# Will this change to a Trainium2 kernel pass its check?

The kernel runs 3 model parts in a row (fnetb, mingru, cerebras) on the 8 cores of one Trainium2 chip. It is written with Tile and Bass and kept as a source tree under src/, which a build step joins into one file. The check builds it, runs it in the instruction-level simulator with the race detector on, and compares the outputs with a reference. The source before the change passes.

## The change

~~~diff
--- a/src/cerebras/mix.py
+++ b/src/cerebras/mix.py
@@ -16,8 +16,7 @@
             for s in (2 * half, 2 * half + 1):
                 lhsT, rhs = mem["values"][:, q, 128 * s : 128 * s + 128], mem["weights_t"][:, s, 4 * q : 4 * q + 4]
                 ins = c.PE.matmul(out[:, 4 * q : 4 * q + 4], lhsT=lhsT, rhs=rhs, start=False, stop=q == 47 and s == 3, skip_group_check=True)
-    c.marks["mixed"] = c.pe, c.pe.by(ins)
-    wait(c.DVE, *c.pe.now)
+    wait(c.DVE, c.pe, c.pe.by(ins))
     v = c.dve.by(c.DVE.tensor_copy(mem["mix_t"][:], out[:, 0:192]))
     c.holds(c.pe, *c.names("new_v", "spread", "values", "weights_t"), out)
     c.holds(c.dve, mem["mix_t"], out)
@@ -28,5 +27,6 @@
     wait(c.POOL, *c.links.ends.now)
     wait(c.POOL, c.dve, mixed)
     c.links.gather(c.links.mix, mem["all_mix"][:], mem["mix_t"][:], settle=False)
+    c.marks["mix sent"] = c.links.cast.now
     c.holds(c.pool, mem["mix_t"], mem["all_mix"])
 
--- a/src/cerebras/out.py
+++ b/src/cerebras/out.py
@@ -23,10 +23,10 @@
     wait(c.DVE, c.pe, summed)
     c.DVE.tensor_copy(x[:, 0:96].bitcast(BF), out)
     v = c.dve.by(c.DVE.bn_stats(x[:, 96:102], out))
-    c.marks["summed"] = c.dve, v
     c.dve.by(c.DVE.tensor_copy(mem["x_own"][:], out))
     wait(c.POOL, c.dve, v)
     c.links.gather(c.links.x, mem["all_x"][:], x[:])
+    c.marks["x sent"] = c.links.cast.now
     c.holds(c.dve, x, mem["x_own"], c.bank[0])
     c.holds(c.pool, x, mem["all_x"])
 
--- a/src/common/stream.py
+++ b/src/common/stream.py
@@ -1,12 +1,12 @@
 from src.common.arena import REGION
 from src.common.tick import Tick, wait, waits
 UNIT, UNITS, DEPTH = 1536, REGION["ring"][1] // 1536, 6
-RUN, SHORT = 1536, 512
+RUN = 1536
 PART = 2048
-def cut(out, source, most):
+def cut(out, source):
     shape = out.shape
     n, d = (1, shape[1]) if len(shape) == 2 else shape[1:]
-    run = most if 2 * d > most else None
+    run = RUN if 2 * d > RUN else None
     if len(shape) == 2:
         k = -(-2 * d // PART)
         return [(out[:, i * d // k : (i + 1) * d // k], source[:, i * d // k : (i + 1) * d // k], run) for i in range(k)]
@@ -22,7 +22,7 @@
     def __init__(self, core):
         self.core, self.ticks = core, [Tick(core.tc, f"load{i}") for i in range(DEPTH)]
         self.rows, self.loads, self.by_name, self.next, self.head, self.issued = [], [], {}, 0, 0, 0
-        self.flown, self.run = [], RUN
+        self.flown = []
         self.placed = {}
     def list(self, rows):
         for row in rows:
@@ -37,8 +37,6 @@
             self.rows.append(load)
             self.loads.append(load)
             self.by_name[name] = load
-    def cut_at(self, run):
-        self.run = run
     def pump(self):
         while self.next < len(self.rows) and self.write(self.rows[self.next]):
             self.next += 1
@@ -59,7 +57,7 @@
         return True
     def fly(self, out, source, tensor, free):
         c, raised = self.core, []
-        for to, piece, run in cut(out, source, self.run):
+        for to, piece, run in cut(out, source):
             tick = self.ticks[len(self.flown) % DEPTH]
             if len(self.flown) >= DEPTH:
                 wait(c.SP, *self.flown[-DEPTH])
--- a/src/plan.py
+++ b/src/plan.py
@@ -1,7 +1,6 @@
 from src.cerebras import config as cerebras_config
 from src.cerebras import plan as cerebras
 from src.common import columns, consts, shared
-from src.common.stream import RUN, SHORT
 from src.common.tick import wait
 from src.fnetb import config as fnetb_config
 from src.fnetb import plan as fnetb
@@ -27,6 +26,6 @@
     rows = [lambda: wait(core.SP, *core.table[2].now), *tables, *early_rows, *(row for pair in zip(first, small) for row in pair), *first[len(small) :]]
     rows += [*gates[1:], *keys(2, 4), *y, *o, *keys(4, 7), *gated[:2], *early(0, 2), *keys(7, 10), *gated[2:], *gated_down, *early(2, 8)]
     rows += [*keys(10, 16), *later(8, 10), *heads[:6], *later(10, 12), *heads[6:], *later(12, 16), *dense[:4]]
-    rows += [("mixed",), lambda: core.stream.cut_at(SHORT), *dense[4:7], ("summed",), *dense[7:9], lambda: core.stream.cut_at(RUN), *dense[9:]]
+    rows += [("mix sent",), *dense[4:5], ("x sent",), *dense[5:]]
     core.stream.list(rows)
 
~~~

## Review

The diff renames the marks "mixed" and "summed" to "mix sent" and "x sent", records both from c.links.cast.now, and drops cut_at. Starting from those names: which lines of src/ set, read or wait on marks, cut_at, SHORT and cast?

~~~text
$ grep -rnE 'marks|cut_at|SHORT|\bcast\b|"mixed"|"summed"|stream\.run' src
src/schedule.py:136:    wait(c.POOL, *c.links.cast.now)
src/common/core.py:23:        self.marks = {}
src/common/stream.py:4:RUN, SHORT = 1536, 512
src/common/stream.py:40:    def cut_at(self, run):
src/common/stream.py:53:            if row[0] in c.marks:
src/common/stream.py:54:                wait(c.SP, *c.marks[row[0]])
src/common/stream.py:55:            return row[0] in c.marks
src/common/exchange.py:20:        self.sent, self.lent, self.cast, self.read = (tick(n) for n in ("sent", "lent", "cast", "read"))
src/common/exchange.py:38:        G.remote_dma_broadcast_einops(theirs, mine, arrived.sem, self.cast.sem, repeat=pattern)
src/common/exchange.py:39:        self.cast.arrives(G.remote_dma_broadcast_local_sem_inc)
src/common/exchange.py:42:            wait(G, *self.cast.now)
src/common/exchange.py:46:        G.remote_dma_broadcast_einops(theirs, mine, arrived.sem, self.cast.sem, rearrange="R p (S f) -> S p R f")
src/common/exchange.py:47:        self.cast.arrives(G.remote_dma_broadcast_local_sem_inc)
src/common/exchange.py:49:        wait(G, *self.cast.now)
src/fnetb/tokens.py:14:    c, out, v, ready = core, core.mem["mixed"], core.pe.n, []
src/fnetb/plan.py:5:    "angles": ("values", 14336, (128, 8, 512), BF), "x_rows": ("values", LATER, (128, 768), BF), "mixed": ("values", LATER + 3072, (128, 3, 512), BF),
src/fnetb/columns.py:8:        terms.append((mem["mixed"][:, i // 2, at : at + 128], rhs, ready[i // 2]))
src/fnetb/columns.py:12:    c.holds(c.pe, mem["mixed"])
src/plan.py:4:from src.common.stream import RUN, SHORT
src/plan.py:30:    rows += [("mixed",), lambda: core.stream.cut_at(SHORT), *dense[4:7], ("summed",), *dense[7:9], lambda: core.stream.cut_at(RUN), *dense[9:]]
src/cerebras/mix.py:19:    c.marks["mixed"] = c.pe, c.pe.by(ins)
src/cerebras/out.py:26:    c.marks["summed"] = c.dve, v
~~~

The grep listed one reader of marks, src/common/stream.py:53-55, setters at mix.py:19 and out.py:26, and cast used in exchange.py:20-49 and schedule.py:136. From those lines: how does the stream handle a mark, the ring head and the load semaphores?

~~~text
$ cat -n src/common/stream.py | sed -n '1,80p'
1	from src.common.arena import REGION
2	from src.common.tick import Tick, wait, waits
3	UNIT, UNITS, DEPTH = 1536, REGION["ring"][1] // 1536, 6
4	RUN, SHORT = 1536, 512
5	PART = 2048
6	def cut(out, source, most):
7	    shape = out.shape
8	    n, d = (1, shape[1]) if len(shape) == 2 else shape[1:]
9	    run = most if 2 * d > most else None
10	    if len(shape) == 2:
11	        k = -(-2 * d // PART)
12	        return [(out[:, i * d // k : (i + 1) * d // k], source[:, i * d // k : (i + 1) * d // k], run) for i in range(k)]
13	    if run:
14	        return [(out[:, i, :], source[:, i, :], run) for i in range(n)]
15	    step = -(-n // -(-2 * n * d // PART))
16	    return [(out[:, i : min(i + step, n), :], source[:, i : min(i + step, n), :], None) for i in range(0, n, step)]
17	class Load:
18	    def __init__(self, name, source, shape, units, at):
19	        self.name, self.source, self.shape, self.units, self.at = name, source, shape, units, at
20	        self.tensor, self.landed, self.freed = None, [], None
21	class Stream:
22	    def __init__(self, core):
23	        self.core, self.ticks = core, [Tick(core.tc, f"load{i}") for i in range(DEPTH)]
24	        self.rows, self.loads, self.by_name, self.next, self.head, self.issued = [], [], {}, 0, 0, 0
25	        self.flown, self.run = [], RUN
26	        self.placed = {}
27	    def list(self, rows):
28	        for row in rows:
29	            if callable(row) or len(row) != 4:
30	                self.rows.append(row)
31	                continue
32	            name, source, shape, units = row
33	            if self.head % UNITS + units > UNITS:
34	                self.head += UNITS - self.head % UNITS
35	            load = Load(name, source, shape, units, self.head)
36	            self.head += units
37	            self.rows.append(load)
38	            self.loads.append(load)
39	            self.by_name[name] = load
40	    def cut_at(self, run):
41	        self.run = run
42	    def pump(self):
43	        while self.next < len(self.rows) and self.write(self.rows[self.next]):
44	            self.next += 1
45	    def write(self, row):
46	        c = self.core
47	        if isinstance(row, Load):
48	            return self.ring_load(row)
49	        if callable(row):
50	            row()
51	            return True
52	        if len(row) == 1:
53	            if row[0] in c.marks:
54	                wait(c.SP, *c.marks[row[0]])
55	            return row[0] in c.marks
56	        if row[4] not in c.free:
57	            return False
58	        self.placed[row[0]] = self.fly(row[3], row[1], row[2], c.free[row[4]])
59	        return True
60	    def fly(self, out, source, tensor, free):
61	        c, raised = self.core, []
62	        for to, piece, run in cut(out, source, self.run):
63	            tick = self.ticks[len(self.flown) % DEPTH]
64	            if len(self.flown) >= DEPTH:
65	                wait(c.SP, *self.flown[-DEPTH])
66	            waits(c.SP, free)
67	            self.flown.append((tick, tick.by(c.SP.dma_start(out=to, in_=piece, max_dma_last_dim=run), 16)))
68	            raised.append(self.flown[-1])
69	            c.holds(tick, tensor)
70	        return raised
71	    def ring_load(self, load):
72	        c, i = self.core, self.issued
73	        over = [x for x in self.loads[:i] if x.at < load.at + load.units - UNITS and x.at + x.units > load.at - UNITS]
74	        if any(x.freed is None for x in over):
75	            return False
76	        load.tensor = c.mem.place(load.name, "ring", load.at % UNITS * UNIT, load.shape)
77	        load.landed = self.fly(load.tensor[:], load.source, load.tensor, [(c.pe, max(x.freed for x in over))] if over else [])
78	        self.issued += 1
79	        return True
80	    def use(self, *names):
~~~

The first grep pointed to src/common/exchange.py, where cast is raised by the broadcasts at lines 38 and 46. Which counts does gather with settle=False leave in cast, and does POOL wait on them?

~~~text
$ cat -n src/common/exchange.py | sed -n '1,75p'
1	from concourse.libnrt import PhysicalAddress
2	from concourse.replica_groups import get_dma_mask_from_physical, logical_to_physical_core_id
3	from src.common.tick import Tick, wait
4	ARMS = 128
5	def route(arm, rank):
6	    there = PhysicalAddress.from_phys(logical_to_physical_core_id(arm.logical - arm.logical % 8 + rank))
7	    return dict(pid=there.pnc, routing_id=there.rid, dma_engine_mask=get_dma_mask_from_physical(arm.pa.phys, there.phys))
8	def engines(to):
9	    return bin(to["dma_engine_mask"]).count("1")
10	def share_out(arm, rank):
11	    to, narrow = route(arm, rank), min(route(arm, r)["dma_engine_mask"] for r in range(8))
12	    if to["dma_engine_mask"] != narrow:
13	        to["dma_engine_mask"] &= ~narrow
14	    assert engines(to) == 8, to
15	    return to
16	class Links:
17	    def __init__(self, core):
18	        tick = lambda name: Tick(core.tc, name, fresh=True)
19	        self.core = core
20	        self.sent, self.lent, self.cast, self.read = (tick(n) for n in ("sent", "lent", "cast", "read"))
21	        self.pair, self.shared = ([tick(f"{n}{e}") for e in range(4)] for n in ("pair", "shared"))
22	        self.ends, self.mix, self.x = (tick(n) for n in ("ends_in", "mix_in", "x_in"))
23	        self.shares = tick("shares_in")
24	        self.rows, self.stats, self.slices = (tick(n) for n in ("rows_in", "stats_in", "slices_in"))
25	        self.hello = tick("hello")
26	        self.root = [tick(f"root{i}") for i in range(3)]
27	        self.reads = dict.fromkeys(range(8), 0)
28	        self.waited = dict.fromkeys(range(8), 0)
29	    def to_pair(self, arrived, read, theirs, mine):
30	        c = self.core
31	        for arm in c.POOL.switch_core_id(n=ARMS):
32	            c.POOL.remote_dma(theirs, mine, arrived.sem, read.sem, **route(arm, arm.logical % 8 ^ 1))
33	        arrived.arrives(16)
34	        read.arrives(16)
35	        return c.pool.by(c.POOL.nop())
36	    def gather(self, arrived, theirs, mine, settle=True, pattern="R p f -> S p R f"):
37	        c, G = self.core, self.core.POOL
38	        G.remote_dma_broadcast_einops(theirs, mine, arrived.sem, self.cast.sem, repeat=pattern)
39	        self.cast.arrives(G.remote_dma_broadcast_local_sem_inc)
40	        arrived.arrives(16)
41	        if settle:
42	            wait(G, *self.cast.now)
43	        c.pool.by(G.nop())
44	    def deal(self, arrived, theirs, mine):
45	        c, G = self.core, self.core.POOL
46	        G.remote_dma_broadcast_einops(theirs, mine, arrived.sem, self.cast.sem, rearrange="R p (S f) -> S p R f")
47	        self.cast.arrives(G.remote_dma_broadcast_local_sem_inc)
48	        arrived.arrives(16)
49	        wait(G, *self.cast.now)
50	        c.pool.by(G.nop())
51	    def arms(self, send, landed=None):
52	        c, after = self.core, dict(self.reads)
53	        for arm in c.POOL.switch_core_id(n=ARMS):
54	            rank = arm.logical % 8
55	            after[rank] = self.reads[rank] + send(arm, rank)
56	            if landed:
57	                if after[rank] > self.waited[rank]:
58	                    c.POOL.wait_ge(self.read.sem, after[rank])
59	                landed(rank)
60	        self.reads = after
61	        if landed:
62	            self.waited = dict(after)
63	        return c.pool.by(c.POOL.nop())
64	    def transfer(self, arm, rank, arrived, theirs, mine, by=route):
65	        to = by(arm, rank)
66	        self.core.POOL.remote_dma(theirs, mine, arrived.sem, self.read.sem, **to)
67	        return engines(to)
68	    def fan_out(self, arrived, theirs, mine, await_=()):
69	        G, transfer = self.core.POOL, self.transfer
70	        def send(arm, rank):
71	            return sum(transfer(arm, r, arrived, theirs, mine(r), share_out) for r in range(8)) if rank == 0 else 0
72	        def landed(rank):
73	            for tick in await_:
74	                G.wait_ge(tick.sem, 8)
75	        return self.arms(send, landed if await_ else None)
~~~

stream.py:52-55 shows a mark becomes an SP wait on a recorded count; exchange.py:38-43 shows settle=False leaves cast unwaited on POOL. The first grep listed schedule.py:136 as a cast wait. In which order are mix, out, pump and that wait emitted?

~~~text
$ cat -n src/schedule.py | sed -n '125,190p'
125	    wait(c.ACT, *c.rows_sent)
126	    ready = turn_over(c, 2, summed, mingru.EPS, False, mem["xt0"], mingru.MLP_GAIN, keep=mem["keep"], idle=16, function=F.Silu)
127	    counts = gated.up(c, mem["xt0"], ready)
128	    c.stream.pump()
129	    product = lambda s: out.product(c, s, "md", 8, lambda f: (c.dve, counts[f // 2, s]))
130	    sums.send(c, 3, product(1))
131	    product(0)
132	    c.keys.flip("adadada")
133	def hand_over(c):
134	    summed = sums.receive(c, 3)
135	    a, d = sums.copy(c, 0, c.mem["keep"], [n for _, n in summed])
136	    wait(c.POOL, *c.links.cast.now)
137	    wait(c.POOL, c.act, a)
138	    wait(c.POOL, c.dve, d)
139	    keep = c.mem["keep"]
140	    c.stream.pump()
141	    of = lambda t, r: t[64 * (r % 2) : 64 * (r % 2) + 64]
142	    c.links.fan_out(c.links.rows, c.mem["row_in"][:], lambda r: of(keep[:], r))
143	    counted = norm.stats(c, [keep[:, 0:384], keep[:, 384:768]], cerebras.EPS, True, [(c.act, a), (c.dve, d)])
144	    wait(c.POOL, *counted[0])
145	    stat = c.mem["stat"][:, 0:4]
146	    v = c.links.fan_out(c.links.stats, c.mem["stat_in"][:, 0:4], lambda r: of(stat, r), (c.links.rows, c.links.stats))
147	    x_slice, row_in = c.mem["x_slice"], c.mem["row_in"]
148	    c.sliced = c.links.swap(c.links.slices, lambda h: x_slice[64 * h : 64 * h + 64, :], lambda r: row_in[:, 192 * (r % 4) : 192 * (r % 4) + 192])
149	    c.holds(c.pool, *c.names("keep", "row_in", "x_slice", "stat", "stat_in"))
150	    c.holds(c.dve, keep)
151	    return v
152	def attention(c, arrived):
153	    mem = c.mem
154	    c.stream.pump()
155	    c.keys.flip("aaaaaaaddad")
156	    assert c.keys.n == BANKS
157	    c.stream.pump()
158	    normalized = intake.normalize(c, arrived)
159	    warm(c, 24)
160	    ready = intake.flip(c, normalized)
161	    warm(c, 6)
162	    q, k = heads.query_and_key(c, ready)
163	    preload(c, F.Exp)
164	    multiplied = scores.multiply(c, q, k)
165	    scored = scores.cached(c, c.keys, q)
166	    new = scores.new(c, multiplied)
167	    c.stream.pump()
168	    d, a, spread = weights.rows(c, scored, new)
169	    v = heads.value(c)
170	    ready = weights.columns(c, d, a)
171	    mix.new(c, spread, v)
172	    mixed = mix.cached(c, ready)
173	    preload(c, F.Sqrt)
174	    mix.exchange(c, mixed)
175	    c.stream.pump()
176	def dense_part(c):
177	    output.exchange(c, output.project(c))
178	    c.stream.pump()
179	    c.holds(c.pool, *c.parts[0])
180	    send_rows(c, 1)
181	    warm(c, 90)
182	    ready = widen.flip(c, widen.normalize(c))
183	    preload(c, F.Gelu_apprx_tanh)
184	    warm(c, 12)
185	    dense.exchange(c, dense.shares(c, ready))
186	    c.holds(c.pool, *c.parts[1])
187	    warm(c, 30)
188	    last.finish(c, dense.total(c), c.third)
~~~

The mark count and the wait both go through Tick (stream.py:2 and exchange.py:3 import it). What do now, by, arrives and wait do in src/common/tick.py, and is a cast wait exact or at-least?

~~~text
$ grep -rnE . src/common/tick.py
1:class Tick:
2:    def __init__(self, tc, name, fresh=False):
3:        self.sem = tc.alloc_semaphore(name, fresh=fresh)
4:        self.name, self.n, self.base, self.seen = name, 0, 0, {}
5:    def by(self, ins, k=1):
6:        ins.then_inc(self.sem, k)
7:        self.n += k
8:        return self.n
9:    def arrives(self, k):
10:        self.n += k
11:        return self.n
12:    @property
13:    def now(self):
14:        return self, self.n
15:def wait(eng, tick, value):
16:    if value > max(tick.base, tick.seen.get(id(eng), 0)):
17:        eng.wait_ge(tick.sem, value - tick.base)
18:        tick.seen[id(eng)] = value
19:def waits(eng, pairs):
20:    for tick, value in pairs:
21:        wait(eng, tick, value)
~~~

tick.py:15-18 shows waits are at-least waits on a running count, and schedule.py:174-178 emits the mix gather, a pump, then the x gather. Hazard: the SP wait for cast at the mix count can be met by cast increments of the x gather, as mix is unsettled. How do the docs judge different increments meeting one wait?

~~~text
$ grep -rnE 'semaphore race|[Ss]emaphore.{0,40}rac(e|y)|rac(e|y).{0,60}semaphore|SemaphoreRace' docs
(library or docs, not printed)
~~~

The schedule calls output.exchange at line 177 and mix.exchange at line 174, and the diff hunk of out.py shows a wait on DVE before the x gather. What must POOL and DVE await in src/cerebras/out.py before the x broadcast is issued, and does any of it order the mix sends?

~~~text
$ cat -n src/cerebras/out.py | sed -n '1,40p'
1	from src.common.arena import BF
2	from src.common.ready import warm
3	from src.common.tick import wait
4	def project(core):
5	    c, mem, out = core, core.mem, core.bank[0][:, 0:192]
6	    w = c.stream.use("co")
7	    wait(c.PE, c.pool, c.sliced)
8	    c.PE.matmul(out, lhsT=mem["ident"][:], rhs=mem["x_slice"][:], start=True, stop=False)
9	    c.PE.matmul(out, lhsT=mem["ones"][:], rhs=mem["o_bias"][:], start=False, stop=False)
10	    warm(c, 40)
11	    wait(c.PE, *c.links.mix.now)
12	    for head in range(12):
13	        g, i = divmod(head, 3)
14	        lhsT = mem["all_mix"][:, 2 * g : 2 * g + 2, :].rearrange("p r (b h) -> p h (r b)", h=3)[:, i]
15	        ins = c.PE.matmul(out, lhsT=lhsT, rhs=w[:, head, :], start=False, stop=head == 11)
16	    v = c.pe.by(ins)
17	    c.stream.free("co")
18	    c.holds(c.pe, *c.names("ident", "x_slice", "ones", "o_bias", "all_mix"), c.bank[0])
19	    return v
20	def exchange(core, summed):
21	    c, mem, x = core, core.mem, core.mem["x_sent"]
22	    out = c.bank[0][:, 0:192]
23	    wait(c.DVE, c.pe, summed)
24	    c.DVE.tensor_copy(x[:, 0:96].bitcast(BF), out)
25	    v = c.dve.by(c.DVE.bn_stats(x[:, 96:102], out))
26	    c.marks["summed"] = c.dve, v
27	    c.dve.by(c.DVE.tensor_copy(mem["x_own"][:], out))
28	    wait(c.POOL, c.dve, v)
29	    c.links.gather(c.links.x, mem["all_x"][:], x[:])
30	    c.holds(c.dve, x, mem["x_own"], c.bank[0])
31	    c.holds(c.pool, x, mem["all_x"])
~~~

The docs hits, 05-dma-engines.md:529 and 02-tile.md:324, do not state the race rule. out.py:11 and 23-29 order the x gather after mix arrivals, yet name no cast wait. Does lib hold the rule for a semaphore race, or for broadcast local increments?

~~~text
$ grep -rnE '[Ss]emaphore.{0,30}[Rr]ac(e|y|ing)|[Rr]ac(e|y|ing).{0,40}[Ss]em|remote_dma_broadcast_local_sem_inc|local_sem.{0,60}(inc|order|complet)' lib/concourse
(library or docs, not printed)
~~~

The grep pointed to lib/concourse/race_detector.pyi:42, where SemaphoreRace is declared, and to examples that wait on the local count. Does the text around that declaration state whether later increments unordered with a wait make it a race, and how broadcast completions are ordered?

~~~text
$ cat -n lib/concourse/race_detector.pyi | sed -n '1,80p'
(library or docs, not printed)
~~~

race_detector.pyi:26-64 shows completion proofs carrying a value and a remote DMA id, but no rule on later increments. The open hazard is two cast raises outstanding at the SP wait. Do the docs state what a wait may conclude when several transfers raise one semaphore?

~~~text
$ grep -rnE '(two|several|other|both|different|later|earlier|next|mixed|more than one) [a-z ]{0,40}(DMA|transfer|increment|broadcast|send)s?[^|]{0,80}(semaphore|count|wait)|local_sem|in flight on one sem|SemaphoreRace' docs
(library or docs, not printed)
~~~

The grep pointed to 05-dma-engines.md:152, saying that, of two DMAs in flight on one semaphore, the later one's completions can let a wait meant for the earlier one pass too soon. Does the passage there say whether the simulator rejects the overlap?

~~~text
$ cat -n docs/trainium-docs/engines/05-dma-engines.md | sed -n '140,165p'
(library or docs, not printed)
~~~

The diff hunk of src/cerebras/mix.py shows POOL waiting for links.ends and the mix count before an unsettled gather. Do those lines hold any cast wait on POOL after the gather, which would keep the x gather from raising cast early?

~~~text
$ cat -n src/cerebras/mix.py | sed -n '1,40p'
1	from src.common.tick import wait, waits
2	def new(core, spread, valued):
3	    c, mem = core, core.mem
4	    wait(c.PE, c.dve, spread)
5	    wait(c.PE, c.act, valued)
6	    for i in range(3):
7	        to = c.bank[1][:, 0:192].rearrange("p (b h) -> p h b", h=3)[:, i]
8	        c.PE.matmul(to, lhsT=mem["new_v"][:, 128 * i : 128 * i + 128], rhs=mem["spread"][:, i, :], start=i == 0, stop=False, skip_group_check=True)
9	def cached(core, ready):
10	    c, mem, out = core, core.mem, core.bank[1]
11	    order = [(i, half) for half in (0, 1) for i in (0, 1, 2)] + [(i, half) for i in range(3, 16) for half in (0, 1)]
12	    for i, half in order:
13	        wait(c.PE, c.dve, ready[half])
14	        waits(c.PE, c.stream.placed[f"value{i}"])
15	        for q in range(3 * i, 3 * i + 3):
16	            for s in (2 * half, 2 * half + 1):
17	                lhsT, rhs = mem["values"][:, q, 128 * s : 128 * s + 128], mem["weights_t"][:, s, 4 * q : 4 * q + 4]
18	                ins = c.PE.matmul(out[:, 4 * q : 4 * q + 4], lhsT=lhsT, rhs=rhs, start=False, stop=q == 47 and s == 3, skip_group_check=True)
19	    c.marks["mixed"] = c.pe, c.pe.by(ins)
20	    wait(c.DVE, *c.pe.now)
21	    v = c.dve.by(c.DVE.tensor_copy(mem["mix_t"][:], out[:, 0:192]))
22	    c.holds(c.pe, *c.names("new_v", "spread", "values", "weights_t"), out)
23	    c.holds(c.dve, mem["mix_t"], out)
24	    return v
25	def exchange(core, mixed):
26	    c, mem = core, core.mem
27	    waits(c.POOL, [c.links.sent.now, c.links.lent.now])
28	    wait(c.POOL, *c.links.ends.now)
29	    wait(c.POOL, c.dve, mixed)
30	    c.links.gather(c.links.mix, mem["all_mix"][:], mem["mix_t"][:], settle=False)
31	    c.holds(c.pool, mem["mix_t"], mem["all_mix"])
~~~

The mix.py lines show no cast wait after the unsettled gather at line 30. The docs passage says that, of two DMAs in flight on a shared semaphore, the later can fill the count awaited for the earlier; it did not say whether the simulator rejects that. The deciding question is whether any read line keeps the x gather's cast raises behind SP's new wait: none does. Whether the detector reports this is what the run shows.

## Verdict

1. The marks change from PE and DVE counts to links.cast.now; stream.py:52-55 turns each into an SP wait. The short DMA run also goes.
2. Before, mix.py:30 left cast unsettled (settle=False, exchange.py:41-42), and the settled x gather at out.py:29 waited on POOL for the whole count of cast, both broadcasts included. No increment outside that total was outstanding.
3. Now schedule.py:174-175 makes SP wait for cast at the mix count, M. tick.py:15-17 makes that an at-least wait.
4. POOL issues the x broadcast on the same cast (exchange.py:38) after out.py:28. That wait follows DVE, PE and mix_in (out.py:11, 23-28). These order mix arrivals at this core, not the local cast increments, and not SP's wait. So both broadcasts can be outstanding, and x's increments can meet SP's wait for M: a semaphore race, the risk that weighs most.
5. The "x sent" wait follows a settled gather, so POOL has seen its whole count before later raises; their order against SP stays open, likely harmless.
6. Deadlock: both marks are set before the pumps at lines 175 and 178, and the co load used at out.py:6 has its users emitted before "x sent"; a cycle looks unlikely.
7. Ring reuse still waits on PE frees (stream.py:73-77), which the change leaves alone. The run length goes to dma_start as max_dma_last_dim at line 67, where each piece is still counted. Whether the build accepts the longer runs is open, likely fine.

Forecast: semaphore race.

## The check

~~~text
tile_stack_fnetb_mingru_cerebras.py: 51 modules, 1744 lines
E   concourse.bass_interp.WorkerRaceCondition: Worker process crashed during simulation: 1 (exit code 1), 2 (exit code 1), 3 (exit code 1), 4 (exit code 1), 5 (exit code 1), 6 (exit code 1), 7 (exit code 1), 8 (exit code 1)
E   Worker 1 raised bass_rust.SemaphoreRace: Pool (I-7263) increments semaphore 124 from 32 to 48 and is not ordered after SP (I-7225)'s wait for it >= 32, which can be met by Pool (I-7221) (incremented it to 32) and also by this update: on hardware the wait may pass after either.
E   (The other workers' errors are in this exception's `raised`, and on stderr.)
1 failed
~~~

## Finding the cause

The output answers the last question: the detector reports SP's wait at 32 on semaphore 124 against Pool's raise from 32 to 48. Two marks now wait on cast, so which broadcasts of src/ raise cast?

~~~text
$ grep -rnE '\.gather\(|\.deal\(|settle|links\.cast|remote_dma_broadcast|Links\(|c\.links\.(mix|x)\b|\.base\b|switch_core_id' src
src/schedule.py:136:    wait(c.POOL, *c.links.cast.now)
src/common/arena.py:7:        self.nc, self.base = nc, -(-nc.sbuf_base // 32) * 32
src/common/arena.py:18:        t = self.nc.alloc_sbuf_tensor_at(name, list(shape), dtype, offset=self.base + start + offset)
src/common/core.py:18:        self.links = Links(self)
src/common/core.py:30:        assert tick.n > tick.base, tick.name
src/common/core.py:40:            t.base, t.seen = t.n, {}
src/common/core.py:48:            self.done.setdefault((tick.sem, n - tick.base), []).append(t[:])
src/common/core.py:50:            if t.n > t.base:
src/common/core.py:51:                self.done.setdefault((t.sem, t.n - t.base), [])
src/common/tick.py:4:        self.name, self.n, self.base, self.seen = name, 0, 0, {}
src/common/tick.py:16:    if value > max(tick.base, tick.seen.get(id(eng), 0)):
src/common/tick.py:17:        eng.wait_ge(tick.sem, value - tick.base)
src/common/exchange.py:31:        for arm in c.POOL.switch_core_id(n=ARMS):
src/common/exchange.py:36:    def gather(self, arrived, theirs, mine, settle=True, pattern="R p f -> S p R f"):
src/common/exchange.py:38:        G.remote_dma_broadcast_einops(theirs, mine, arrived.sem, self.cast.sem, repeat=pattern)
src/common/exchange.py:39:        self.cast.arrives(G.remote_dma_broadcast_local_sem_inc)
src/common/exchange.py:41:        if settle:
src/common/exchange.py:46:        G.remote_dma_broadcast_einops(theirs, mine, arrived.sem, self.cast.sem, rearrange="R p (S f) -> S p R f")
src/common/exchange.py:47:        self.cast.arrives(G.remote_dma_broadcast_local_sem_inc)
src/common/exchange.py:53:        for arm in c.POOL.switch_core_id(n=ARMS):
src/mingru/carry.py:26:    c.links.gather(c.links.ends, mem["steps_t"][:, 1, :], mem["step_t"][:], False, "R p f -> S (R p) f")
src/cerebras/mix.py:29:    c.links.gather(c.links.mix, mem["all_mix"][:], mem["mix_t"][:], settle=False)
src/cerebras/mix.py:30:    c.marks["mix sent"] = c.links.cast.now
src/cerebras/widen.py:9:        wait(eng, *c.links.x.now)
src/cerebras/dense.py:50:    c.links.deal(c.links.shares, c.mem["came"][:], out[:])
src/cerebras/out.py:11:    wait(c.PE, *c.links.mix.now)
src/cerebras/out.py:28:    c.links.gather(c.links.x, mem["all_x"][:], x[:])
src/cerebras/out.py:29:    c.marks["x sent"] = c.links.cast.now
~~~

The check's message names I-7221, I-7225 and I-7263 without source lines. Does check.log give the source positions of these instructions, or different semaphore values on other workers?

~~~text
$ grep -rnE 'I-7221|I-7225|I-7263|SemaphoreRace|semaphore 124|src/' check.log
29:bass_rust.SemaphoreRace: Pool (I-7263) increments semaphore 124 from 32 to 48 and is not ordered after SP (I-7225)'s wait for it >= 32, which can be met by Pool (I-7221) (incremented it to 32) and also by this update: on hardware the wait may pass after either.
43:bass_rust.SemaphoreRace: Pool (I-7263) increments semaphore 124 from 32 to 48 and is not ordered after SP (I-7225)'s wait for it >= 32, which can be met by Pool (I-7221) (incremented it to 32) and also by this update: on hardware the wait may pass after either.
57:bass_rust.SemaphoreRace: Pool (I-7263) increments semaphore 124 from 32 to 48 and is not ordered after SP (I-7225)'s wait for it >= 32, which can be met by Pool (I-7221) (incremented it to 32) and also by this update: on hardware the wait may pass after either.
71:bass_rust.SemaphoreRace: Pool (I-7263) increments semaphore 124 from 32 to 48 and is not ordered after SP (I-7225)'s wait for it >= 32, which can be met by Pool (I-7221) (incremented it to 32) and also by this update: on hardware the wait may pass after either.
85:bass_rust.SemaphoreRace: Pool (I-7263) increments semaphore 124 from 32 to 48 and is not ordered after SP (I-7225)'s wait for it >= 32, which can be met by Pool (I-7221) (incremented it to 32) and also by this update: on hardware the wait may pass after either.
99:bass_rust.SemaphoreRace: Pool (I-7263) increments semaphore 124 from 32 to 48 and is not ordered after SP (I-7225)'s wait for it >= 32, which can be met by Pool (I-7221) (incremented it to 32) and also by this update: on hardware the wait may pass after either.
113:bass_rust.SemaphoreRace: Pool (I-7263) increments semaphore 124 from 32 to 48 and is not ordered after SP (I-7225)'s wait for it >= 32, which can be met by Pool (I-7221) (incremented it to 32) and also by this update: on hardware the wait may pass after either.
127:bass_rust.SemaphoreRace: Pool (I-7263) increments semaphore 124 from 32 to 48 and is not ordered after SP (I-7225)'s wait for it >= 32, which can be met by Pool (I-7221) (incremented it to 32) and also by this update: on hardware the wait may pass after either.
142:E   Worker 1 raised bass_rust.SemaphoreRace: Pool (I-7263) increments semaphore 124 from 32 to 48 and is not ordered after SP (I-7225)'s wait for it >= 32, which can be met by Pool (I-7221) (incremented it to 32) and also by this update: on hardware the wait may pass after either.
~~~

The grep shows four cast raises: carry.py:26, mix.py:29, out.py:28 and dense.py:50, and a rebase at core.py:40; check.log prints no source lines for the instructions. Does core.py rebase ticks between hand_over and attention, which decides whether 32 is the mix count or the x count?

~~~text
$ cat -n src/common/core.py | sed -n '1,75p'
1	from src.common.arena import Arena
2	from src.common.columns import Columns
3	from src.common.exchange import Links
4	from src.common.stream import Stream
5	from src.common.tick import Tick
6	class Core:
7	    def __init__(self, tc, ins, outs):
8	        self.tc, self.nc, self.ins, self.outs = tc, tc.nc, ins, outs
9	        nc = tc.nc
10	        self.PE, self.ACT, self.DVE, self.POOL, self.SP = nc.tensor, nc.scalar, nc.vector, nc.gpsimd, nc.sync
11	        self.pe, self.act, self.dve, self.pool = (Tick(tc, n) for n in ("pe", "act", "dve", "pool"))
12	        self.first, self.early, self.small, self.last = (Tick(tc, n) for n in ("first", "early", "small", "last"))
13	        self.table = [Tick(tc, f"table{i}") for i in range(7)]
14	        self.mem = Arena(nc)
15	        self.bank = self.mem.banks
16	        self.columns = Columns(self)
17	        self.stream = Stream(self)
18	        self.links = Links(self)
19	        self.listed = [self.pe, self.act, self.dve, self.pool, self.first, self.early, self.small, self.last]
20	        self.listed += self.table + self.stream.ticks
21	        self.together = [self.first, self.early, self.small, self.last, *self.table]
22	        self.free = {}
23	        self.marks = {}
24	        self.evacuated = [[] for _ in range(8)]
25	        self.kept = 0
26	        self.held = {}
27	    def section(self, name):
28	        return Section(self, name)
29	    def holds(self, tick, *tensors):
30	        assert tick.n > tick.base, tick.name
31	        self.held.update({(id(t), tick.name): (tick, tick.n, t) for t in tensors})
32	    def names(self, *names):
33	        return [self.mem[n] for n in names]
34	class Section:
35	    def __init__(self, core, name):
36	        self.core, self.name = core, name
37	    def __enter__(self):
38	        c = self.core
39	        for t in c.listed:
40	            t.base, t.seen = t.n, {}
41	        self.done, c.held = {}, {}
42	        self.ctx = c.tc.tile_critical(name=self.name, done=self.done)
43	        return self.ctx.__enter__()
44	    def __exit__(self, *error):
45	        c = self.core
46	        for tick, n, t in c.held.values():
47	            n = tick.n if tick in c.together else n
48	            self.done.setdefault((tick.sem, n - tick.base), []).append(t[:])
49	        for t in c.listed:
50	            if t.n > t.base:
51	                self.done.setdefault((t.sem, t.n - t.base), [])
52	        return self.ctx.__exit__(*error)
~~~

The deal at dense.py:50 is another raise of cast, after the x gather. Which lines before it would make POOL wait, and does any of them depend on the weights SP loads after its mark wait?

~~~text
$ cat -n src/cerebras/dense.py | sed -n '1,65p'
1	from concourse import mybir
2	from src.common import ring
3	from src.common.ready import nudge
4	from src.common.tick import wait
5	from src.cerebras.config import UP_BIAS
6	GELU = mybir.ActivationFunctionType.Gelu_apprx_tanh
7	def up(core, f, ready):
8	    c, mem, bank, order = core, core.mem, ring.take(core, 4 + f % 4), list(ready)
9	    for k in order:
10	        wait(c.PE, *ready[k])
11	        w, first, last = c.stream.by_name[f"cu{k // 2}"].tensor, k == order[0], k == order[-1]
12	        ins = c.PE.matmul(bank[:, 0:128], lhsT=w[:, k % 2, 128 * f : 128 * f + 128], rhs=mem["h2_t"][:, k, :], start=first, stop=last)
13	        if f == 0 and not last:
14	            nudge(c)
15	    wait(c.ACT, c.pe, c.pe.by(ins))
16	    c.act.by(c.ACT.activation(mem["hidden3"][:, f, :], bank[:, 0:128], GELU, bias=c.columns.col(UP_BIAS, f), scale=1.0))
17	    ring.done(c, 4 + f % 4, c.act)
18	    return c.act.n
19	def down(core, f, ready):
20	    c, counts = core, []
21	    w = c.stream.use(f"cd{f}")
22	    wait(c.PE, c.act, ready)
23	    for b in range(4):
24	        ins = c.PE.matmul(c.bank[b][:, 0:384], lhsT=c.mem["hidden3"][:, f, :], rhs=w[:, 384 * b : 384 * b + 384], start=f == 0, stop=f == 5, skip_group_check=True)
25	        counts.append(c.pe.by(ins))
26	    return counts
27	def shares(core, ready):
28	    c, hidden = core, []
29	    c.stream.use(*(f"cu{k}" for k in range(6)))
30	    for f in range(6):
31	        hidden.append(up(c, f, ready))
32	        if f >= 2:
33	            down(c, f - 2, hidden[f - 2])
34	    down(c, 4, hidden[4])
35	    counts = down(c, 5, hidden[5])
36	    c.stream.free(*(f"{n}{k}" for n in ("cu", "cd") for k in range(6)))
37	    c.holds(c.pe, *c.names("h2_t", "hidden3"), *c.bank)
38	    c.holds(c.act, *c.names("hidden3", "cols"))
39	    return counts
40	def exchange(core, counts):
41	    c, out = core, core.mem["shares"]
42	    for b in range(4):
43	        eng, tick = ((c.ACT, c.act), (c.DVE, c.dve))[b % 2]
44	        wait(eng, c.pe, counts[b])
45	        to, bank = out[:, 384 * b : 384 * b + 384], c.bank[b]
46	        tick.by(eng.tensor_copy(to, bank[:, 0:384]) if b % 2 else eng.copy(to, bank[:, 0:384]))
47	        c.holds(tick, out, bank)
48	    wait(c.POOL, *c.act.now)
49	    wait(c.POOL, *c.dve.now)
50	    c.links.deal(c.links.shares, c.mem["came"][:], out[:])
51	    c.holds(c.pool, out, c.mem["came"])
52	def total(core):
53	    c, mem, bank = core, core.mem, ring.take(core, 4)
54	    out = bank[:, 0:192]
55	    wait(c.PE, *c.last.now)
56	    c.PE.matmul(out, lhsT=mem["ones"][:], rhs=mem["end_bias"][:], start=True, stop=False)
57	    wait(c.PE, *c.links.shares.now)
58	    for r in range(8):
59	        ins = c.PE.matmul(out, lhsT=mem["ident"][:], rhs=mem["came"][:, r, :], start=False, stop=r == 7)
60	    c.holds(c.pe, *c.names("ones", "end_bias", "ident", "came"), bank)
61	    return c.pe.by(ins)
~~~

If ticks are rebased at a switch of blocks, the counts in the message depend on the place. Where does src/ begin and end the blocks that rebase ticks, and in which of them do carry, attention and dense_part run?

~~~text
$ grep -rnE 'hand_over|attention\(|dense_part|critical|no_sync_barrier|carry\.|\.close\(|\.open\(|section|sem_clear|free_semaphore|alloc_semaphore|Tick\(' src
src/schedule.py:22:    with c.section("all layers"):
src/schedule.py:26:        attention(c, hand_over(c))
src/schedule.py:27:        dense_part(c)
src/schedule.py:105:    joined = carry.join(c, scan.ends(c))
src/schedule.py:107:    carry.exchange(c, joined)
src/schedule.py:112:    received = carry.receive(c)
src/schedule.py:114:    counts = trail.trail(c, carry.combine(c, received), prepared)
src/schedule.py:133:def hand_over(c):
src/schedule.py:152:def attention(c, arrived):
src/schedule.py:176:def dense_part(c):
src/common/core.py:11:        self.pe, self.act, self.dve, self.pool = (Tick(tc, n) for n in ("pe", "act", "dve", "pool"))
src/common/core.py:12:        self.first, self.early, self.small, self.last = (Tick(tc, n) for n in ("first", "early", "small", "last"))
src/common/core.py:13:        self.table = [Tick(tc, f"table{i}") for i in range(7)]
src/common/core.py:27:    def section(self, name):
src/common/core.py:42:        self.ctx = c.tc.tile_critical(name=self.name, done=self.done)
src/common/stream.py:23:        self.core, self.ticks = core, [Tick(core.tc, f"load{i}") for i in range(DEPTH)]
src/common/tick.py:3:        self.sem = tc.alloc_semaphore(name, fresh=fresh)
src/common/exchange.py:18:        tick = lambda name: Tick(core.tc, name, fresh=True)
~~~

core.py:19-20 and 39-40 rebase listed ticks and no Links tick, so cast runs ends 16, mix 32, x 48; I-7263 fits the x gather. A separate local semaphore for mix is the candidate. What does alloc_semaphore with fresh allow or demand in tile.py?

~~~text
$ grep -rnE 'fresh|def alloc_semaphore|spare' lib/concourse/tile.py
(library or docs, not printed)
~~~

exchange.py:42 settles x on the total of cast, which until now also covered mix. If mix gets its own tick, does open_sends.py, named in an earlier grep for sends with local_sem, say which waits end the send's reads?

~~~text
$ cat -n lib/concourse/open_sends.py | sed -n '1,60p'
(library or docs, not printed)
~~~

core.py and the greps show a single section and no rebase of Links ticks; the lines of open_sends.py read do not name an engine for the wait, so POOL keeps one. The tile.py hits did not settle limits on fresh semaphores. The patch asks: does a local semaphore used by mix alone remove the race?

The message names semaphore 124: SP (I-7225) waits for 32, which Pool (I-7221) raised, and Pool (I-7263) raises it from 32 to 48. cast is raised by carry.py:26, mix.py:29, out.py:28 and dense.py:50. At 16 per raise, read from the message's 48 minus 32, the counts are ends 16, mix 32, x 48, so these are likely the mix gather, SP's "mix sent" wait and the x gather. The x gather waits behind PE and DVE (out.py:11, 23-28), which use co and arrivals of mix, not the load behind SP's wait, so nothing orders it after SP. The line mix.py:30, added by the change, set it off. The deal is ordered: it follows PE's use of loads (dense.py:29) issued after "x sent".

~~~diff
--- a/src/cerebras/mix.py
+++ b/src/cerebras/mix.py
@@ -26,7 +26,7 @@
     waits(c.POOL, [c.links.sent.now, c.links.lent.now])
     wait(c.POOL, *c.links.ends.now)
     wait(c.POOL, c.dve, mixed)
-    c.links.gather(c.links.mix, mem["all_mix"][:], mem["mix_t"][:], settle=False)
-    c.marks["mix sent"] = c.links.cast.now
+    c.links.gather(c.links.mix, mem["all_mix"][:], mem["mix_t"][:], settle=False, cast=c.links.mix_cast)
+    c.marks["mix sent"] = c.links.mix_cast.now
     c.holds(c.pool, mem["mix_t"], mem["all_mix"])
 
--- a/src/cerebras/out.py
+++ b/src/cerebras/out.py
@@ -26,6 +26,7 @@
     c.dve.by(c.DVE.tensor_copy(mem["x_own"][:], out))
     wait(c.POOL, c.dve, v)
     c.links.gather(c.links.x, mem["all_x"][:], x[:])
+    wait(c.POOL, *c.links.mix_cast.now)
     c.marks["x sent"] = c.links.cast.now
     c.holds(c.dve, x, mem["x_own"], c.bank[0])
     c.holds(c.pool, x, mem["all_x"])
--- a/src/common/exchange.py
+++ b/src/common/exchange.py
@@ -21,6 +21,7 @@
         self.pair, self.shared = ([tick(f"{n}{e}") for e in range(4)] for n in ("pair", "shared"))
         self.ends, self.mix, self.x = (tick(n) for n in ("ends_in", "mix_in", "x_in"))
         self.shares = tick("shares_in")
+        self.mix_cast = tick("mix_cast")
         self.rows, self.stats, self.slices = (tick(n) for n in ("rows_in", "stats_in", "slices_in"))
         self.hello = tick("hello")
         self.root = [tick(f"root{i}") for i in range(3)]
@@ -33,13 +34,13 @@
         arrived.arrives(16)
         read.arrives(16)
         return c.pool.by(c.POOL.nop())
-    def gather(self, arrived, theirs, mine, settle=True, pattern="R p f -> S p R f"):
-        c, G = self.core, self.core.POOL
-        G.remote_dma_broadcast_einops(theirs, mine, arrived.sem, self.cast.sem, repeat=pattern)
-        self.cast.arrives(G.remote_dma_broadcast_local_sem_inc)
+    def gather(self, arrived, theirs, mine, settle=True, pattern="R p f -> S p R f", cast=None):
+        c, G, cast = self.core, self.core.POOL, cast or self.cast
+        G.remote_dma_broadcast_einops(theirs, mine, arrived.sem, cast.sem, repeat=pattern)
+        cast.arrives(G.remote_dma_broadcast_local_sem_inc)
         arrived.arrives(16)
         if settle:
-            wait(G, *self.cast.now)
+            wait(G, *cast.now)
         c.pool.by(G.nop())
     def deal(self, arrived, theirs, mine):
         c, G = self.core, self.core.POOL
~~~

The check likely passes: mix_cast is raised once, so SP's first wait has one source, and the deal's raise of cast is ordered behind SP's second wait through the dense loads. The main doubt is a semaphore race at the deal, should those loads not order it.

~~~text
tile_stack_fnetb_mingru_cerebras.py: 51 modules, 1746 lines
Relative error of output 0 in the simulator: 3.646e-03
Relative error of output 1 in the simulator: 6.452e-03
Relative error of output 2 in the simulator: 7.542e-03
1 passed
~~~

The fix was run again with one part left out at a time (lines of the changed kernel):
- src/cerebras/mix.py:29: needed; without it: E   concourse.bass_interp.WorkerRaceCondition: Worker process crashed during simulation: 1 (exit code 1), 2 (exit code 1), 3 (exit code 1), 4 (exit code 1), 5 (exit code 1), 6 (exit code 1), 7 (exit c
- src/cerebras/out.py:29: not needed, the check passes without it.
- src/common/exchange.py:24: needed; without it: E   AttributeError: 'common_exchange__Links' object has no attribute 'mix_cast'
- src/common/exchange.py:36: needed; without it: E   TypeError: common_exchange__Links.gather() got an unexpected keyword argument 'cast'
- src/common/exchange.py:42: not needed, the check passes without it.

What is left of the fix, which passes:

~~~diff
--- a/src/cerebras/mix.py
+++ b/src/cerebras/mix.py
@@ -26,7 +26,7 @@
     waits(c.POOL, [c.links.sent.now, c.links.lent.now])
     wait(c.POOL, *c.links.ends.now)
     wait(c.POOL, c.dve, mixed)
-    c.links.gather(c.links.mix, mem["all_mix"][:], mem["mix_t"][:], settle=False)
-    c.marks["mix sent"] = c.links.cast.now
+    c.links.gather(c.links.mix, mem["all_mix"][:], mem["mix_t"][:], settle=False, cast=c.links.mix_cast)
+    c.marks["mix sent"] = c.links.mix_cast.now
     c.holds(c.pool, mem["mix_t"], mem["all_mix"])
 
--- a/src/common/exchange.py
+++ b/src/common/exchange.py
@@ -21,6 +21,7 @@
         self.pair, self.shared = ([tick(f"{n}{e}") for e in range(4)] for n in ("pair", "shared"))
         self.ends, self.mix, self.x = (tick(n) for n in ("ends_in", "mix_in", "x_in"))
         self.shares = tick("shares_in")
+        self.mix_cast = tick("mix_cast")
         self.rows, self.stats, self.slices = (tick(n) for n in ("rows_in", "stats_in", "slices_in"))
         self.hello = tick("hello")
         self.root = [tick(f"root{i}") for i in range(3)]
@@ -33,10 +34,10 @@
         arrived.arrives(16)
         read.arrives(16)
         return c.pool.by(c.POOL.nop())
-    def gather(self, arrived, theirs, mine, settle=True, pattern="R p f -> S p R f"):
-        c, G = self.core, self.core.POOL
-        G.remote_dma_broadcast_einops(theirs, mine, arrived.sem, self.cast.sem, repeat=pattern)
-        self.cast.arrives(G.remote_dma_broadcast_local_sem_inc)
+    def gather(self, arrived, theirs, mine, settle=True, pattern="R p f -> S p R f", cast=None):
+        c, G, cast = self.core, self.core.POOL, cast or self.cast
+        G.remote_dma_broadcast_einops(theirs, mine, arrived.sem, cast.sem, repeat=pattern)
+        cast.arrives(G.remote_dma_broadcast_local_sem_inc)
         arrived.arrives(16)
         if settle:
             wait(G, *self.cast.now)
~~~

## Why

The mix gather (mix.py:29) and the x gather (out.py:28) both raised the semaphore cast, and the change made SP wait on its count through the mark "mix sent". The first run ended in SemaphoreRace: SP's wait for 32 on semaphore 124 could be met by Pool's raise to 32 and by its raise to 48, not ordered after that wait. The message gives no source lines; that these were mix and x is inferred from the order and size of the raises. With mix counted on mix_cast, the check passed; without the patch's mix.py part it ended in WorkerRaceCondition, its details cut off.

In these runs, SP's wait for mix failed on a semaphore that the x gather also raised, unordered after it, and held on mix's own semaphore; the source before had no such SP wait.

Read before the verdict: src/common/stream.py:1-80, src/common/exchange.py:1-75, src/schedule.py:125-190, src/cerebras/out.py:1-40, lib/concourse/race_detector.pyi:1-80, docs/trainium-docs/engines/05-dma-engines.md:140-165, src/cerebras/mix.py:1-40.
